# Will this change to a Trainium2 kernel pass its check?

The kernel runs 4 model parts in a row (lintf, samvit, mingru, tinystar) on the 8 cores of one Trainium2 chip. It is written with Tile and Bass and kept as a source tree under src/, which a build step joins into one file. The check builds it, runs it in the instruction-level simulator with the race detector on, and compares the outputs with a reference. The source before the change passes.

## The change

~~~diff
--- a/src/common/elu.py
+++ b/src/common/elu.py
@@ -1,7 +1,7 @@
 from src.common.isa import ALU, FN
-def elu1(p, out, bank, low, grown, mark):
+def elu1(p, out, bank, low, grown, mark, free=None):
     v, half = bank.ap, bank.ap.shape[-1] // 2
-    m = p.act.after(mark).activation(low, v, FN.Relu, scale=-1.0)
+    m = p.act.after(mark, free).activation(low, v, FN.Relu, scale=-1.0)
     for h in (slice(0, half), slice(half, 2 * half)):
         g = p.act.after(m).activation(grown[:, h], low[:, h], FN.Exp, scale=-1.0)
         out_mark = p.dve.after(g).scalar_tensor_tensor(out[:, h], v[:, h], 0.0, grown[:, h], ALU.max, ALU.add)
--- a/src/lintf/attend.py
+++ b/src/lintf/attend.py
@@ -44,5 +44,6 @@
 def stage(p):
     spin(p, 6, 5, p.ident_ready)
     hT = norm(p)
-    return share(p, keys_values(p, hT))
+    kv = keys_values(p, hT)
+    return kv[0], share(p, kv)
 
--- a/src/lintf/mix.py
+++ b/src/lintf/mix.py
@@ -2,31 +2,30 @@
 from src.common.isa import ALU
 from src.common.mm import bias_col, bias_row, chain, cols_by, rows_by
 from src.common.turn import bf16, turn
-from src.common.warm import spin
 from src.lintf import config as C
 ALL = slice(0, 512)
 RESIDUAL = 7
-def queries(p):
+def queries(p, k):
     t, bank = p.t, p.bank[5]
     for j in range(4):
         s = slice(j * 128, j * 128 + 128)
         steps = cols_by(t("l.hT"), t("l.wq"), s) + [bias_col(p, t("l.rows"), C.ROW_Q, s, 128)]
-        m = chain(p, bank.ap[:, s], steps)
-    return elu1(p, t("l.qT").rearrange("p j r -> p (j r)"), bank, t("l.low"), t("l.exp"), m)
+        m = chain(p, bank.ap[:, s], steps, p.stream.mark("l.wq"))
+    return elu1(p, t("l.qT").rearrange("p j r -> p (j r)"), bank, t("l.low"), t("l.exp"), m, k)
 def residual(p):
     t = p.t
-    return chain(p, p.bank[RESIDUAL].ap, [(t("ident"), t("l.x")), bias_row(p, t("l.rows"), C.ROW_O, ALL, 128)], part="first")
-def summed(p):
+    return chain(p, p.bank[RESIDUAL].ap, [(t("ident"), t("l.x")), bias_row(p, t("l.rows"), C.ROW_O, ALL, 128)], p.bank[RESIDUAL].free, part="first")
+def summed(p, states):
     t, bank = p.t, p.bank[6]
     out = bank.ap[:, 0:260]
-    m = chain(p, out, [(t("ident"), t("l.states")[:, s, :]) for s in range(8)])
+    m = chain(p, out, [(t("ident"), t("l.states")[:, s, :]) for s in range(8)], [states.there, bank.free])
     return p.act.after(m).copy(t("l.state").rearrange("p j f -> p (j f)"), out)
 def ratio(p, q, state):
     t, pair = p.t, p.pairs[0]
     for par in range(2):
         lo, out = par * 64, pair[:, par, 0:260].rearrange("p (j f) -> p j f", j=4)
         for j in range(4):
-            lane = p.pe.after(q, state)
+            lane = p.pe.after(q, state, p.bank[par].free)
             m = (lane if j == 3 else lane.quiet).matmul(out[:, j, :], t("l.qT")[lo : lo + 64, j, :], t("l.state")[lo : lo + 64, j, :], start=True, stop=True)
     both = pair[:, :, 0:260].rearrange("p a (j f) -> p a j f", j=4)
     den = t("l.den")
@@ -41,11 +40,10 @@
     b = p.act.after(high).copy(t("l.mT")[:, 2:4, :], src(3))
     p.bank[2].free, p.bank[3].free = a, b
     return [a, b]
-def stage(p):
-    q = queries(p)
+def stage(p, k, states):
+    q = queries(p, k)
     residual(p)
-    spin(p, 4, 12)
-    state = summed(p)
+    state = summed(p, states)
     mT = ratio(p, q, state)
-    return chain(p, p.bank[RESIDUAL].ap, rows_by(p.t("l.mT"), p.t("l.wo"), ALL), mT, part="next")
+    return chain(p, p.bank[RESIDUAL].ap, rows_by(p.t("l.mT"), p.t("l.wo"), ALL), [mT, p.stream.mark("l.wo")], part="next")
 
--- a/src/lintf/mlp.py
+++ b/src/lintf/mlp.py
@@ -24,9 +24,9 @@
 def stage(p, x1):
     t, bank = p.t, p.bank[RESIDUAL]
     p.act.engine.preload_act_table(FN.Gelu_apprx_tanh)
-    spin(p, 4, 7)
+    spin(p, 4, 6)
     h2 = norm(p, x1)
-    hid = up_gelu(p, t("l.hid"), t("l.h2T"), t("l.up"), t("l.cols"), C.BIAS_UP, (0, 1, 2, 3), h2, [p.stream.mark("l.up1", "l.up2", "l.up3")] * 4)
+    hid = up_gelu(p, t("l.hid"), t("l.h2T"), t("l.up"), t("l.cols"), C.BIAS_UP, (0, 1, 2, 3), h2, [p.stream.mark("l.up0", "l.up1", "l.up2", "l.up3")] * 4)
     steps = [(t("l.hid")[:, j, :], t("l.down")[:, j, :], hid[j], p.stream.mark(f"l.down{j // 8}")) for j in range(16)]
     m = chain(p, bank.ap, [bias_row(p, t("l.rows"), C.ROW_DOWN, ALL, 128)] + steps, bank.free, part="next")
     return p.dve.after(m).tensor_copy(t("l.pair")[:, 1, :], bank.ap)
--- a/src/mingru/mlp.py
+++ b/src/mingru/mlp.py
@@ -11,11 +11,10 @@
     return p.bank[RESIDUAL].ap[: C.ROWS, :]
 def early(p):
     t = p.t
-    spin(p, 1, 6)
-    chain(p, residual(p), [(t("m.order"), t("m.y1")[:, 0:512]), bias_row(p, t("m.rows"), 0, ALL, C.ROWS)], part="first")
-def stage(p):
+    chain(p, residual(p), [(t("m.order"), t("m.y1")[:, 0:512]), bias_row(p, t("m.rows"), 0, ALL, C.ROWS)], p.bank[RESIDUAL].free, part="first")
+def stage(p, trail):
     t, rows = p.t, C.ROWS
-    x1 = chain(p, residual(p), rows_by(t("m.gT"), t("m.wo"), ALL), part="next")
+    x1 = chain(p, residual(p), rows_by(t("m.gT"), t("m.wo"), ALL), [trail.there, p.stream.mark("m.wo")], part="next")
     p.stream.through("t.wv", after=x1)
     spin(p, 1, 6)
     root = t("root")[:, 0:1]
@@ -28,7 +27,7 @@
         for b, w in ((gb, t("m.gate")), (ub, t("m.up"))):
             for n in range(4):
                 j = 4 * c + n
-                m = chain(p, p.bank[b].ap[:, n * rows : n * rows + rows], [(w[:, k, j * 128 : j * 128 + 128], t("m.h2T")[:, k, :]) for k in range(4)], h2)
+                m = chain(p, p.bank[b].ap[:, n * rows : n * rows + rows], [(w[:, k, j * 128 : j * 128 + 128], t("m.h2T")[:, k, :]) for k in range(4)], [h2, p.stream.mark("m.gate", "m.up"), p.bank[b].free])
             if b == gb:
                 view = lambda bank: bank.ap[:, 0 : 4 * rows].rearrange("p (n r) -> p n r", n=4)
                 g = p.act.after(m).activation(t("m.sg")[:, 4 * c : 4 * c + 4, :], view(p.bank[gb]), FN.Silu)
--- a/src/mingru/plan.py
+++ b/src/mingru/plan.py
@@ -23,13 +23,13 @@
         ("m.down", (128, 12, 512), BF16),
     ]),
     *pack("act", 0, (A, T), [("m.y1", (64, 768), BF16)]),
-    *pack("act", 2048, (A, G), [
+    *pack("act", 2048, (A, M), [
         ("m.total", (64, 2), F32),
         ("m.junk", (64, 512), BF16),
         ("m.xn", (64, 512), BF16),
         ("m.piece", (128, 4, 48), BF16),
     ]),
-    *pack("act", 5120, (G, G), [
+    *pack("act", 5120, (A, M), [
         ("m.th", (128, 320), F32),
         ("m.keep", (128, 320), F32),
         ("m.feed", (128, 320), F32),
@@ -37,7 +37,7 @@
         ("m.side", (128, 320), F32),
         ("m.g", (128, 8, 40), BF16),
     ]),
-    *pack("act", 2048, (M, T), [
+    *pack("act", 12288, (A, T), [
         ("m.xn2", (40, 512), BF16),
         ("m.h2T", (128, 4, 40), BF16),
         ("m.sg", (128, 12, 40), F32),
--- a/src/mingru/scan.py
+++ b/src/mingru/scan.py
@@ -7,12 +7,12 @@
     p.act.engine.preload_act_table(FN.Silu)
     m = consts.columns(p, t("m.vec"), t("m.cols")[:, 0:2], 7, None, p.act)
     p.pool.after(m).tensor_scalar(t("m.cols")[:, 2:3], t("m.cols")[:, 1:2], C.SHIFT, 0.5, ALU.add, ALU.mult)
-def stage(p):
+def stage(p, pieces):
     t, cols = p.t, p.t("m.cols")
     f, u, y = (p.bank[b].ap[:, 0 : C.LENGTH] for b in (4, 5, 6))
     x = t("m.pieces").rearrange("p r (k m j) -> p k m r j", k=4, j=4)
     over = lambda w: [(w[:, k, :], x[:, k, 0:10, :, :]) for k in range(4)]
-    mf, mu, my = chain(p, f, over(t("m.wf"))), chain(p, u, over(t("m.wu"))), chain(p, y, over(t("m.wy")))
+    mf, mu, my = chain(p, f, over(t("m.wf")), [pieces.there, p.stream.mark("m.wf", "m.wu", "m.wy"), [p.bank[b].free for b in (4, 5, 6)]]), chain(p, u, over(t("m.wu"))), chain(p, y, over(t("m.wy")))
     th, keep, feed, trail, side = (t("m." + n) for n in ("th", "keep", "feed", "trail", "side"))
     a = p.act.after(mf).activation(th, f, FN.Tanh, bias=cols[:, 2:3], scale=0.5)
     k = p.dve.after(a).tensor_scalar(keep, th, 0.5, 0.5, ALU.mult, ALU.add)
--- a/src/mingru/windows.py
+++ b/src/mingru/windows.py
@@ -8,12 +8,12 @@
     p.pool.tensor_tensor(t("m.fold"), ident[:, 0:64], ident[:, 64:128], ALU.add)
     p.pool.tensor_copy(t("m.order")[:, 0 : C.CRIT], ident[:N, C.REST : C.ROWS])
     p.pool.tensor_copy(t("m.order")[:, C.CRIT : C.ROWS], ident[:N, 0 : C.REST])
-def stage(p):
-    t, fold, halves = p.t, p.t("m.fold"), p.t("s.halves")
+def stage(p, halves):
+    t, fold, src = p.t, p.t("m.fold"), p.t("s.halves")
     low, twin, high = p.bank[0], p.bank[1], p.bank[2]
-    a = chain(p, low.ap[:N, :], [(fold, halves[:, 0:512])])
-    b = chain(p, twin.ap[:N, :], [(fold, halves[:, 0:512])])
-    c = chain(p, high.ap[:N, 0:256], [(fold, halves[:, 512:768])])
+    a = chain(p, low.ap[:N, :], [(fold, src[:, 0:512])], halves)
+    b = chain(p, twin.ap[:N, :], [(fold, src[:, 0:512])])
+    c = chain(p, high.ap[:N, 0:256], [(fold, src[:, 512:768])])
     y = p.dve.after(a).tensor_copy(t("m.y1")[:, 0:512], low.ap[:N, :])
     total, root = t("m.total")[:, 0:1], t("m.total")[:, 1:2]
     s = p.act.after(b).activation(t("m.junk"), twin.ap[:N, :], FN.Square, accum_out=total)
@@ -22,8 +22,8 @@
     xn = p.dve.after(y, s).scalar_tensor_tensor(t("m.xn"), t("m.y1")[:, 0:512], root, t("m.ga"), ALU.mult, ALU.mult)
     c = p.act.after(c).copy(t("m.y1")[:, 512:768], high.ap[:N, 0:256])
     (m,) = turn(p, t("m.xn"), (3,), ([0, 1, 2, 3],), xn)
-    src = bf16(p.bank[3])[:, 0 : 4 * N].rearrange("p (k r) -> p k r", k=4)
-    piece = p.dve.after(m).tensor_copy(t("m.piece"), src[:, :, 0 : C.SENT])
+    turned = bf16(p.bank[3])[:, 0 : 4 * N].rearrange("p (k r) -> p k r", k=4)
+    piece = p.dve.after(m).tensor_copy(t("m.piece"), turned[:, :, 0 : C.SENT])
     low.free, twin.free, high.free, p.bank[3].free = y, s, c, piece
-    return piece
+    return piece, c
 
--- a/src/samvit/attend.py
+++ b/src/samvit/attend.py
@@ -4,7 +4,6 @@
 from src.common.mm import bias_row, chain, cols_by, rows_by
 from src.common.norm import centred, statistics
 from src.common.turn import bf16, scaled, turn
-from src.common.warm import spin
 from src.samvit import config as C
 EVEN, ODD = 5, 6
 def prepare(p):
@@ -14,7 +13,6 @@
     p.dve.tensor_scalar(t("s.half")[:2, :], t("s.rows")[:2, :], 0.5, None, ALU.mult)
     for par, b in enumerate((EVEN, ODD)):
         chain(p, p.bank[b].ap[:, 0:384], [(t("flip"), t("s.hank")[:, par::2, :])], part="first")
-    spin(p, 4, 12)
 def norm(p, side):
     t, cols = p.t, p.t("s.cols")
     x = t("s.x").rearrange("p a f -> p (a f)")
--- a/src/samvit/mlp.py
+++ b/src/samvit/mlp.py
@@ -14,12 +14,12 @@
         cols = C.COLS[c]
         steps = [(t("ident"), x[:, C.CHUNKS[c]]), bias_row(p, t("s.rows"), C.ROW_O, cols, 128)]
         steps += [(t("s.mT")[:, k, :], t("s.own")[:, k, cols]) for k in range(3)]
-        chain(p, out, steps, part="first")
-def projected(p):
+        chain(p, out, steps, [p.bank[2].free, p.bank[3].free], part="first")
+def projected(p, heads):
     t = p.t
     other = t("s.other").rearrange("p (k r) -> p k r", k=3)
     for c, out in enumerate(halves(p, RESIDUAL)):
-        x1 = chain(p, out, [(other[:, k, :], t("s.far")[:, k, C.COLS[c]]) for k in range(3)], part="next")
+        x1 = chain(p, out, [(other[:, k, :], t("s.far")[:, k, C.COLS[c]]) for k in range(3)], [heads.there, p.stream.mark("s.far")], part="next")
     return x1
 def norm(p, x1):
     t, cols = p.t, p.t("s.cols")
@@ -37,19 +37,18 @@
         marks.append(m)
     xh = p.act.after(xn).activation(t("s.xh"), row, FN.Copy, scale=0.5)
     return marks, xh
-def stage(p):
+def stage(p, heads):
     t = p.t
     p.act.engine.preload_act_table(FN.Gelu_apprx_tanh)
-    spin(p, 4, 10)
-    x1 = projected(p)
+    x1 = projected(p, heads)
     p.stream.through("t.kn", after=x1)
-    spin(p, 4, 7)
+    spin(p, 4, 6)
     h2, xh = norm(p, x1)
-    hid = up_gelu(p, t("s.hid"), t("s.h2T"), t("s.up"), t("s.cols"), C.BIAS_UP, (0, 1, 6, 7), h2, [None] * 3)
+    hid = up_gelu(p, t("s.hid"), t("s.h2T"), t("s.up"), t("s.cols"), C.BIAS_UP, (0, 1, 6, 7), h2, [p.stream.mark("s.up0", "s.up1", "s.up2")] * 3)
     for c, out in enumerate(halves(p, PARTIAL)):
         steps = [bias_row(p, t("s.half"), C.ROW_DOWN, C.COLS[c], 128)]
         steps += [(t("s.hid")[:, j, :], t("s.down")[:, j, C.COLS[c]], hid[j], p.stream.mark(f"s.down{j // 6}")) for j in range(12)]
-        m = chain(p, out, steps)
+        m = chain(p, out, steps, p.bank[4 + c].free)
         m = p.dve.after(m, xh).tensor_tensor(t("s.part")[:, C.COLS[c]], out, t("s.xh")[:, C.COLS[c]], ALU.add)
     return m
 
--- a/src/samvit/plan.py
+++ b/src/samvit/plan.py
@@ -23,7 +23,7 @@
         ("s.xn", (128, 768), BF16),
         ("s.mT", (128, 3, 128), BF16),
     ]),
-    *pack("act", 4096, (A, A), [
+    *pack("act", 4096, (A, M), [
         ("s.hT", (128, 6, 128), BF16),
         ("s.qT", (128, 3, 128), BF16),
         ("s.kT", (128, 3, 128), BF16),
@@ -33,7 +33,7 @@
         ("s.pr", (128, 2, 3, 128), BF16),
         ("s.prT", (128, 2, 3, 128), BF16),
     ]),
-    *pack("act", 4096, (M, M), [
+    *pack("act", 11392, (A, M), [
         ("s.xh", (128, 768), F32),
         ("s.h2T", (128, 6, 128), BF16),
         ("s.hid", (128, 12, 128), BF16),
--- a/src/schedule.py
+++ b/src/schedule.py
@@ -36,60 +36,52 @@
         fill(p, nc.sync.partition_id())
         side = nc.vector.snap(nc.vector.partition_id() // 4)
         p.gathered = slots.gathered(p)
-        with p.section("l_attend"):
+        with p.section("lintf"):
             p.stream.through("l.up0")
             consts.make(p)
-            mine = l_attend.stage(p)
+            k, mine = l_attend.stage(p)
             states = exchange.gather(p, "states", t("l.states"), t("l.mine").rearrange("p j f -> p (j f)"), mine)
-            p.stream.through("l.down1", after=states.here)
-        with p.section("l_mlp"):
-            p.stream.through("s.own")
-            y = l_mlp.stage(p, l_mix.stage(p))
+            p.stream.through("s.own", after=states.here)
+            y = l_mlp.stage(p, l_mix.stage(p, k, states))
             rows = exchange.swap(p, "rows", t("l.pair")[:, 0, :], t("l.pair")[:, 1, :], y)
             p.stream.through("s.far", after=rows.here)
-        with p.section("s_attend"):
+        with p.section("samvit"):
             s_attend.prepare(p)
             qk, v = s_attend.stage(p, side)
             exchange.gather(p, "y0", p.gathered["y0"], t("l.pair")[:, 1, :], v)
+            m_windows.prepare(p)
             mT = s_scores.stage(p, qk, v)
             heads = exchange.swap(p, "heads", t("s.other"), t("s.mT").rearrange("p j r -> p (j r)"), mT)
             p.stream.through("s.down1", after=heads.here)
-        with p.section("s_mlp"):
-            m_windows.prepare(p)
             s_mlp.early(p)
-            part = s_mlp.stage(p)
-            halves = exchange.scatter(p, "halves", t("s.halves"), t("s.part"), part, "R (m S j) c -> S (R m j) c", m=4, j=4)
-        with p.section("m_scan"):
+            part = s_mlp.stage(p, heads)
+            exchange.scatter(p, "halves", t("s.halves"), t("s.part"), part, "R (m S j) c -> S (R m j) c", m=4, j=4)
+        with p.section("mingru"):
             m_scan.prepare(p)
             t_keys.turn(p, range(0, 6), (4, 5), t_keys.double(p))
-            piece = m_windows.stage(p)
+            piece, y1 = m_windows.stage(p, None)
             pieces = exchange.gather(p, "pieces", t("m.pieces"), t("m.piece").rearrange("p k r -> p (k r)"), piece)
             p.stream.through("m.up", after=pieces.here)
-        with p.section("m_gates"):
             t_keys.turn(p, range(6, 12), (0, 1))
-            g = m_scan.stage(p)
-            exchange.scatter(p, "trail", t("m.gT"), t("m.g"), g)
-            exchange.gather(p, "y1", p.gathered["y1"], t("m.y1"), g)
+            g = m_scan.stage(p, pieces)
+            trail = exchange.scatter(p, "trail", t("m.gT"), t("m.g"), g)
+            exchange.gather(p, "y1", p.gathered["y1"], t("m.y1"), y1)
+            m_mlp.early(p)
+            m_mlp.stage(p, trail)
         outputs.by_rank(p, p.outs[0], p.gathered["y0"])
-        with p.section("m_mlp"):
-            m_mlp.early(p)
-            m_mlp.stage(p)
-        with p.section("t_attend"):
+        outputs.by_fours(p, p.outs[1], p.gathered["y1"], 0, 16, 0)
+        with p.section("tinystar"):
             p.stream.through("t.down")
             t_query.prepare(p)
             q, kv = t_query.stage(p)
             mT = t_attend.stage(p, q, *kv)
             t_mlp.early(p)
             h2 = t_mlp.project(p, mT)
-            exchange.gather(p, "h2s", t("t.h2s"), t("t.h2T").rearrange("p k r -> p (k r)"), h2)
+            h2s = exchange.gather(p, "h2s", t("t.h2s"), t("t.h2T").rearrange("p k r -> p (k r)"), h2)
             exchange.gather(p, "y2", p.gathered["y2"], t("m.y2"), h2)
-        outputs.by_fours(p, p.outs[1], p.gathered["y1"], 0, 16, 0)
+            shares = exchange.scatter(p, "shares", t("t.shares"), t("t.part"), t_mlp.stage(p, h2s), "R p (S c) -> S p R c")
+            exchange.gather(p, "all", t("t.all"), t("t.y"), t_total.stage(p, shares))
         outputs.by_fours(p, p.outs[2], p.gathered["y2"], 7, 3, 0)
         outputs.by_fours(p, p.outs[2], p.gathered["y2"], 0, 7, 3)
-        with p.section("t_mlp"):
-            part = t_mlp.stage(p)
-            exchange.scatter(p, "shares", t("t.shares"), t("t.part"), part, "R p (S c) -> S p R c")
-        with p.section("t_sum"):
-            exchange.gather(p, "all", t("t.all"), t("t.y"), t_total.stage(p))
-        nc.sync.dma_start(out=p.outs[3], in_=t("t.all").rearrange("p s c -> p (s c)"))
+        nc.scalar.dma_start(out=p.outs[3], in_=t("t.all").rearrange("p s c -> p (s c)"))
 
--- a/src/tinystar/mlp.py
+++ b/src/tinystar/mlp.py
@@ -25,13 +25,13 @@
     p.act.engine.preload_act_table(FN.Gelu_apprx_tanh)
     p.act.after(xn).copy(t("t.x1"), row)
     return h2
-def stage(p):
+def stage(p, h2s):
     t = p.t
     x = t("t.h2s").rearrange("p s (k m j) -> p k m s j", k=6, j=4)
-    hid = up_gelu(p, t("t.hid"), x, t("t.up"), t("t.cols"), C.BIAS_UP, (0, 1, 2), None, [None] * 3, per_bank=1)
+    hid = up_gelu(p, t("t.hid"), x, t("t.up"), t("t.cols"), C.BIAS_UP, (0, 1, 2), h2s.there, [p.stream.mark("t.up")] * 3, per_bank=1)
     marks = []
     for c, out in enumerate(banks(p, C.TOTAL)):
-        steps = [(t("t.sel"), t("t.x1")[:, C.COLS[c]]), bias_row(p, t("t.eighth"), C.ROW_DOWN, C.COLS[c], C.TOTAL)] + [(t("t.hid")[:, j, :], t("t.down")[:, j, C.COLS[c]], hid[j]) for j in range(3)]
+        steps = [(t("t.sel"), t("t.x1")[:, C.COLS[c]]), bias_row(p, t("t.eighth"), C.ROW_DOWN, C.COLS[c], C.TOTAL)] + [(t("t.hid")[:, j, :], t("t.down")[:, j, C.COLS[c]], hid[j], p.stream.mark("t.down")) for j in range(3)]
         m = chain(p, out, steps)
         marks.append(p.dve.after(m).tensor_copy(t("t.part")[:, C.COLS[c]], out) if c == 0 else p.act.after(m).copy(t("t.part")[:, C.COLS[c]], out))
     return marks
--- a/src/tinystar/plan.py
+++ b/src/tinystar/plan.py
@@ -26,7 +26,7 @@
         ("t.up", (128, 6, 384), BF16),
         ("t.down", (128, 3, 768), BF16),
     ]),
-    *pack("act", 11520, (A, S), [
+    *pack("act", 2048, (A, S), [
         ("t.xn", (12, 768), BF16),
         ("t.hT", (128, 6, 12), BF16),
         ("t.hf", (128, 6, 12), F32),
--- a/src/tinystar/total.py
+++ b/src/tinystar/total.py
@@ -1,6 +1,6 @@
 from src.common.isa import ALU, X
-def stage(p):
+def stage(p, shares):
     t = p.t
-    m = p.dve.tensor_reduce(t("t.sum"), t("t.shares").rearrange("p r c -> p c r"), X, ALU.add)
+    m = p.dve.after(shares.there).tensor_reduce(t("t.sum"), t("t.shares").rearrange("p r c -> p c r"), X, ALU.add)
     return p.dve.after(m).tensor_copy(t("t.y"), t("t.sum"))
 
~~~

## Review

The change merges sections and replaces section boundaries with explicit marks. Which files make up src/, so that the section and exchange code can be opened?

~~~text
$ wc -l src/*
    1 src/NAME
  206 src/build.py
   51 src/common/arena.py
   36 src/common/consts.py
    9 src/common/elu.py
   32 src/common/exchange.py
   17 src/common/gelu.py
    8 src/common/isa.py
   38 src/common/lanes.py
   16 src/common/mm.py
   16 src/common/norm.py
    7 src/common/outputs.py
   50 src/common/program.py
   16 src/common/slots.py
   46 src/common/stream.py
   20 src/common/turn.py
    8 src/common/warm.py
   47 src/lintf/attend.py
    6 src/lintf/config.py
   20 src/lintf/loads.py
   50 src/lintf/mix.py
   32 src/lintf/mlp.py
   35 src/lintf/plan.py
   16 src/main.py
    7 src/mingru/config.py
   15 src/mingru/loads.py
   38 src/mingru/mlp.py
   47 src/mingru/plan.py
   27 src/mingru/scan.py
   28 src/mingru/windows.py
   52 src/samvit/attend.py
    9 src/samvit/config.py
   24 src/samvit/loads.py
   54 src/samvit/mlp.py
   42 src/samvit/plan.py
   48 src/samvit/scores.py
   94 src/schedule.py
   65 src/tinystar/attend.py
   10 src/tinystar/config.py
   15 src/tinystar/keys.py
   41 src/tinystar/loads.py
   37 src/tinystar/mlp.py
   54 src/tinystar/plan.py
   61 src/tinystar/query.py
    5 src/tinystar/total.py
 1556 total
~~~

The listing names src/common/program.py at 50 lines, likely the holder of sections and banks. What does a section do at its end, and what do the bank free marks hold at its start?

~~~text
$ cat -n src/common/program.py | sed -n '1,50p'
1	from contextlib import contextmanager
2	from src.common.arena import Arena
3	from src.common.lanes import EPOCH, Lane
4	from src.common.stream import Stream
5	class Bank:
6	    def __init__(self, ap):
7	        self.ap, self.free = ap, None
8	class Program:
9	    def __init__(self, tc, ins, outs, plan, stack):
10	        self.tc, self.nc = tc, tc.nc
11	        nc = tc.nc
12	        self.ins = {k: v[tuple(slice(None) for _ in v.shape)] for k, v in ins.items()}
13	        self.outs = [v[:, :] for v in outs]
14	        engines = dict(pe=nc.tensor, act=nc.scalar, dve=nc.vector, pool=nc.gpsimd)
15	        self.lanes = {k: Lane(k, e, tc.alloc_semaphore("lane_" + k)) for k, e in engines.items()}
16	        self.pe, self.act, self.dve, self.pool = (self.lanes[k] for k in engines)
17	        self.arena = Arena(tc, plan, stack)
18	        self.pairs = self.arena.pairs
19	        self.bank = [Bank(self.pairs[i // 2][:, i % 2, :]) for i in range(8)]
20	        self.stream = Stream(self)
21	        self.entered = False
22	    def t(self, name):
23	        return self.arena.ap(name)
24	    @contextmanager
25	    def section(self, name):
26	        done = {}
27	        EPOCH[0] += 1
28	        with self.tc.tile_critical(name=name, done=done):
29	            for lane in self.lanes.values():
30	                lane.begin()
31	            for bank in self.bank:
32	                bank.free = None
33	            self.stream.begin()
34	            self.finished, self.foreign = {}, []
35	            yield
36	            self.stream.finish(done)
37	            for sem, count, ap in self.foreign:
38	                done.setdefault((sem, count), []).append(whole(ap))
39	            for lane in self.lanes.values():
40	                assert lane.covered, f"{name}: the last instructions of {lane.name} raise nothing"
41	                if lane.count:
42	                    late = [whole(a) for n, a in lane.touched.items() if n not in self.finished]
43	                    done.setdefault((lane.sem, lane.count), []).extend(late)
44	            for tensor, mark in self.finished.values():
45	                done.setdefault((mark.sem, mark.count), []).append(tensor)
46	    def finish(self, ap, mark):
47	        self.finished[ap.tensor.name] = (whole(ap), mark)
48	def whole(ap):
49	    t = ap.tensor
50	    return t[tuple(slice(None) for _ in t.shape)]
~~~

The listing names src/common/exchange.py at 32 lines. Which semaphores does each exchange raise, and what do the marks here and there mean?

~~~text
$ cat -n src/common/exchange.py | sed -n '1,32p'
1	from concourse.replica_groups import get_cc_xor_peer_info
2	from src.common.isa import GROUP
3	from src.common.lanes import Mark
4	CORES_PER_NODE = 128
5	class Sent:
6	    def __init__(self, here, there):
7	        self.here, self.there = here, there
8	def _semaphores(p, name):
9	    return [p.tc.alloc_semaphore(f"{name}_{end}", fresh=True) for end in ("in", "out")]
10	def _track(p, arrived, n, dst, sent, m, src):
11	    p.foreign += [(arrived, n, dst), (sent, m, src)]
12	    return Sent(Mark(sent, m), Mark(arrived, n))
13	def _broadcast(p, name, dst, src, ready, **how):
14	    arrived, sent = _semaphores(p, name)
15	    pool = p.pool.after(ready).engine
16	    if not p.entered:
17	        how["bir_kernel_barrier"], p.entered = GROUP, True
18	    trigger = pool.remote_dma_broadcast_einops(dst, src, remote_sem=arrived, local_sem=sent, **how)
19	    return _track(p, arrived, trigger.ins.remote_sem_inc(), dst, sent, pool.remote_dma_broadcast_local_sem_inc, src)
20	def gather(p, name, every, mine, ready):
21	    return _broadcast(p, name, every, mine, ready, repeat="R p f -> S p R f")
22	def scatter(p, name, out, mine, ready, pattern="R p S f -> S p R f", **sizes):
23	    return _broadcast(p, name, out, mine, ready, rearrange=pattern, sizes=sizes or None)
24	def swap(p, name, theirs, mine, ready):
25	    arrived, sent = _semaphores(p, name)
26	    pool = p.nc.gpsimd
27	    for arm in pool.switch_core_id(n=CORES_PER_NODE):
28	        peer = get_cc_xor_peer_info(arm.logical, 4)
29	        pool.wait_ge(ready.sem, ready.count)
30	        pool.remote_dma(theirs, mine, remote_sem=arrived, local_sem=sent, pid=peer.peer_pid, routing_id=peer.peer_routing_id, dma_engine_mask=peer.peer_dma_mask)
31	    n = bin(peer.peer_dma_mask).count("1")
32	    return _track(p, arrived, n, theirs, sent, n, mine)
~~~

Section entry at program.py lines 29 to 34 clears each bank.free and restarts lanes and stream; exchange.py returns here and there marks. How does a lane count its increments, and what does after with a mark or None do?

~~~text
$ cat -n src/common/lanes.py | sed -n '1,38p'
1	EPOCH = [0]
2	class Mark:
3	    def __init__(self, sem, count):
4	        self.sem, self.count, self.epoch = sem, count, EPOCH[0]
5	class Quiet:
6	    def __init__(self, lane):
7	        self.lane = lane
8	    def __getattr__(self, op):
9	        return lambda *args, **how: self.lane.issue(op, False, args, how)
10	class Lane:
11	    def __init__(self, name, engine, sem):
12	        self.name, self.engine, self.sem = name, engine, sem
13	        self.quiet = Quiet(self)
14	        self.begin()
15	    def begin(self):
16	        self.count, self.covered, self.seen, self.touched = 0, True, {}, {}
17	    def after(self, *marks):
18	        for m in marks:
19	            if isinstance(m, (list, tuple)):
20	                self.after(*m)
21	            elif m is not None and m.epoch == EPOCH[0] and self.seen.get(id(m.sem), 0) < m.count:
22	                self.engine.wait_ge(m.sem, m.count)
23	                self.seen[id(m.sem)] = m.count
24	        return self
25	    def issue(self, op, marked, args, how):
26	        for a in (*args, *how.values()):
27	            tensor = getattr(a, "tensor", None)
28	            if tensor is not None and tensor.name not in self.touched:
29	                self.touched[tensor.name] = a
30	        inst = getattr(self.engine, op)(*args, **how)
31	        self.covered = marked
32	        if not marked:
33	            return None
34	        inst.then_inc(self.sem, 1)
35	        self.count += 1
36	        return Mark(self.sem, self.count)
37	    def __getattr__(self, op):
38	        return lambda *args, **how: self.issue(op, True, args, how)
~~~

Lane.after at line 21 drops marks of another epoch. Hazards: lost waits on PSUM banks and exchanges. How does chain place its waits, and in which step does a mark inside a step count?

~~~text
$ cat -n src/common/mm.py | sed -n '1,16p'
1	def chain(p, out, steps, ready=None, part=None):
2	    for i, (a, b, *marks) in enumerate(steps):
3	        last = i == len(steps) - 1
4	        lane = p.pe.after(ready, marks)
5	        m = (lane if last else lane.quiet).matmul(out, a, b, start=part != "next" and i == 0, stop=last, skip_group_check=part is not None)
6	    return m
7	def rows_by(xT, w, cols):
8	    return [(xT[:, k, :], w[:, k, cols]) for k in range(xT.shape[1])]
9	def cols_by(xT, w, cols):
10	    return [(w[:, k, cols], xT[:, k, :]) for k in range(xT.shape[1])]
11	def bias_row(p, stack, i, cols, rows):
12	    n = i + 1
13	    return (p.t("ident")[:n, i : i + 1].to_broadcast([n, rows]), stack[:n, cols])
14	def bias_col(p, stack, i, cols, rows):
15	    n = i + 1
16	    return (stack[:n, cols], p.t("ident")[:n, i : i + 1].to_broadcast([n, rows]))
~~~

mm.py waits only for marks passed to it, and Sent marks carry the epoch of their section. In src/common/gelu.py, which lines name a bank, set free, or define up_gelu?

~~~text
$ grep -rnE 'bank|free|def |after\(|elu|matmul' src/common/gelu.py
3:def up_gelu(p, hid, xT, w, cols, bias, ring, ready, landed, per_bank=PER_BANK):
6:    for g in range(0, tiles, per_bank):
7:        bank = p.bank[ring[(g // per_bank) % len(ring)]]
8:        mine = range(g, min(g + per_bank, tiles))
11:                lane = p.pe.after(ready, landed[g // per_bank], bank.free)
13:                m = (lane if last else lane.quiet).matmul(bank.ap[:, (j - g) * rows : (j - g + 1) * rows], w[:, k, j * 128 : j * 128 + 128], xT[:, k, :], start=k == 0, stop=k == deep - 1)
15:            marks.append(p.act.after(m).activation(hid[:, j, :], bank.ap[:, (j - g) * rows : (j - g + 1) * rows], FN.Gelu_apprx_tanh, bias=cols[:, bias + j : bias + j + 1]))
16:        bank.free = marks[-1]
~~~

gelu.py line 11 waits for ready, landed and bank.free, line 15 gives one ACT mark per tile. In tinystar the new section joins t_mlp.project to t_mlp.stage, where the diff shows t.x1 copied by ACT after xn. What in mlp.py orders the matmul on t.x1, and the PAIR banks, behind that copy?

~~~text
$ cat -n src/tinystar/mlp.py | sed -n '1,37p'
1	from src.common.gelu import up_gelu
2	from src.common.isa import FN
3	from src.common.mm import bias_row, chain, rows_by
4	from src.common.norm import centred, statistics
5	from src.tinystar import config as C
6	from src.tinystar.query import affine, turned
7	B = C.SEQS
8	PAIR = 2
9	def banks(p, rows):
10	    return [p.pairs[PAIR][:rows, 0, :], p.pairs[PAIR][:rows, 1, 0:256]]
11	def early(p):
12	    t = p.t
13	    for c, out in enumerate(banks(p, B)):
14	        steps = [(t("ident")[:B, :B], t("m.y2")[:B, C.CHUNKS[c]]), bias_row(p, t("t.rows"), C.ROW_O, C.COLS[c], B)]
15	        chain(p, out, steps, [p.bank[4].free, p.bank[5].free], part="first")
16	def project(p, mT):
17	    t = p.t
18	    for c, out in enumerate(banks(p, B)):
19	        x1 = chain(p, out, rows_by(t("t.mT"), t("t.wo"), C.COLS[c]), [mT, p.stream.mark("t.wo")], part="next")
20	    row = p.pairs[PAIR][:B, :, :].rearrange("p a f -> p (a f)")[:, 0:768]
21	    root = statistics(p, row, C.COLS, t("stat"), t("mean"), t("root")[:, 0:1], C.EPS, x1)
22	    xn = centred(p, t("t.xn"), row, t("mean"), t("root")[:, 0:1], root)
23	    m, src = turned(p, t("t.xn"), range(6), 1, xn)
24	    h2 = affine(p, t("t.h2T"), src, C.GAIN_M, C.BIAS_M, m)
25	    p.act.engine.preload_act_table(FN.Gelu_apprx_tanh)
26	    p.act.after(xn).copy(t("t.x1"), row)
27	    return h2
28	def stage(p):
29	    t = p.t
30	    x = t("t.h2s").rearrange("p s (k m j) -> p k m s j", k=6, j=4)
31	    hid = up_gelu(p, t("t.hid"), x, t("t.up"), t("t.cols"), C.BIAS_UP, (0, 1, 2), None, [None] * 3, per_bank=1)
32	    marks = []
33	    for c, out in enumerate(banks(p, C.TOTAL)):
34	        steps = [(t("t.sel"), t("t.x1")[:, C.COLS[c]]), bias_row(p, t("t.eighth"), C.ROW_DOWN, C.COLS[c], C.TOTAL)] + [(t("t.hid")[:, j, :], t("t.down")[:, j, C.COLS[c]], hid[j]) for j in range(3)]
35	        m = chain(p, out, steps)
36	        marks.append(p.dve.after(m).tensor_copy(t("t.part")[:, C.COLS[c]], out) if c == 0 else p.act.after(m).copy(t("t.part")[:, C.COLS[c]], out))
37	    return marks
~~~

mlp.py line 26 copies t.x1 on ACT; stage line 34 reads t.x1 in a step without a mark, and line 35 gives chain no ready. The diff adds h2s.there to up_gelu alone. Do turned and affine in query.py put an ACT mark on banks 0, 1 or 2 that covers line 26?

~~~text
$ cat -n src/tinystar/query.py | sed -n '1,61p'
1	from src.common import consts
2	from src.common.isa import ALU, FN
3	from src.common.mm import bias_col, bias_row, chain, cols_by, rows_by
4	from src.common.norm import centred, statistics
5	from src.common.turn import bf16
6	from src.tinystar import config as C
7	B = C.SEQS
8	TILES = (0, 1, 2, 3, 0, 1)
9	def prepare(p):
10	    t, pool = p.t, p.pool
11	    p.cols_t = consts.columns(p, t("t.vec"), t("t.cols"), 7, None, p.act)
12	    pool.tensor_copy(t("t.swap")[:, 0:64], t("ident")[:, 64:128])
13	    pool.tensor_copy(t("t.swap")[:, 64:128], t("ident")[:, 0:64])
14	    pool.tensor_copy(t("t.sel"), t("t.pick"))
15	    p.dve.tensor_scalar(t("t.eighth"), t("t.rows")[0:2, :], 0.125, None, ALU.mult)
16	    p.act.engine.preload_act_table(FN.Exp)
17	    p.zeros = [pool.memset(t("t.qq"), 0.0), pool.memset(t("t.pr")[:, :, 1, 320:384], 0.0)]
18	def affine(p, out, src, gain, bias, mark):
19	    cols, shape = p.t("t.cols"), [128, 6, B]
20	    m = p.dve.after(mark).tensor_tensor(p.t("t.hf"), src, cols[:, gain : gain + 6].rearrange("p (k a) -> p k a", a=1).to_broadcast(shape), ALU.mult)
21	    return p.dve.after(m).tensor_tensor(out, p.t("t.hf"), cols[:, bias : bias + 6].rearrange("p (k a) -> p k a", a=1).to_broadcast(shape), ALU.add)
22	def turned(p, xn, tiles, bank, mark):
23	    dst = bf16(p.bank[bank])[:, 0 : 6 * B]
24	    for n, k in enumerate(tiles):
25	        lane = p.pe.after(mark, p.bank[bank].free)
26	        m = (lane if n == 5 else lane.quiet).transpose(dst[:, n * B : n * B + B], xn[:, k * 128 : k * 128 + 128], p.t("ident")[:B, :B])
27	    return m, dst.rearrange("p (k r) -> p k r", k=6)
28	def stage(p):
29	    t, cols = p.t, p.t("t.cols")
30	    x = t("m.y2")[:B, :]
31	    root = statistics(p, x, C.CHUNKS, t("stat"), t("mean"), t("root")[:, 0:1], C.EPS, None)
32	    xn = centred(p, t("t.xn")[:, 0:512], x, t("mean"), t("root")[:, 0:1], root)
33	    m, src = turned(p, t("t.xn"), TILES, 0, xn)
34	    hT = affine(p, t("t.hT"), src, C.GAIN_A, C.BIAS_A, [m, p.cols_t])
35	    p.bank[0].free = hT
36	    q, qb = None, p.bank[1]
37	    for j in range(6):
38	        q = chain(p, qb.ap[:, j * B : j * B + B], cols_by(t("t.hT"), t("t.wq"), slice(j * 128, j * 128 + 128)), hT)
39	    out = qb.ap[:, 0 : 6 * B].rearrange("p (k r) -> p k r", k=6)
40	    bias = cols[:, C.BIAS_Q : C.BIAS_Q + 6].rearrange("p (k a) -> p k a", a=1).to_broadcast([128, 6, B])
41	    q = p.dve.after(q).tensor_tensor(t("t.hf"), out, bias, ALU.add)
42	    q = p.dve.after(q).tensor_scalar(t("t.qT"), t("t.hf"), C.SCALE, None, ALU.mult)
43	    s = chain(p, p.bank[0].ap[:, 0 : 6 * B], [(t("t.swap"), t("t.qT").rearrange("p k r -> p (k r)"))], [q, p.bank[0].free])
44	    swapped = p.bank[0].ap[:, 0 : 6 * B].rearrange("p (k r) -> p k r", k=6)
45	    marks = []
46	    for lo, even, odd in ((0, t("t.qT"), swapped), (64, swapped, t("t.qT"))):
47	        for first, src in ((0, even), (6, odd)):
48	            dst, part = t("t.qq")[lo : lo + 64, :, first : first + 6], src[lo : lo + 64, :, :].rearrange("p k r -> p r k")
49	            marks.append(p.act.after(s, p.zeros).copy(dst, part) if src is swapped else p.dve.after(s, p.zeros).tensor_copy(dst, part))
50	    p.bank[0].free = marks
51	    return marks, new_entries(p, hT)
52	def new_entries(p, hT):
53	    t, rows = p.t, p.t("t.rows")
54	    kb, vb = p.bank[2], p.bank[3]
55	    wk = t("t.wk").rearrange("p k a e -> p k (a e)")
56	    k = chain(p, kb.ap[:, 0:B], cols_by(t("t.hT"), wk, slice(0, 128)) + [bias_col(p, rows, C.ROW_K, slice(0, 128), B)], hT)
57	    v = chain(p, vb.ap[:B, 0:64], rows_by(t("t.hT"), t("t.wv"), slice(0, 64)) + [bias_row(p, rows, C.ROW_V, slice(0, 64), B)])
58	    k = p.act.after(k).copy(t("t.kT")[64:128, :, 2, 64], kb.ap[64:128, 0:B])
59	    v = p.act.after(v).copy(t("t.vnew"), vb.ap[:B, 0:64])
60	    kb.free = vb.free = v
61	    return k, p.stream.move(t("t.vn")[64:65, :, 5, :], t("t.vnew"), v)
~~~

query.py lines 18 to 27 show affine on DVE and no bank.free set by turned, so nothing there covers the ACT copy at mlp.py line 26. Bank.free values could still name a later ACT mark. Where does src/ set free?

~~~text
$ grep -rnE '\bfree\b.* = |\.free = |x1"\)' src
src/tinystar/query.py:35:    p.bank[0].free = hT
src/tinystar/query.py:50:    p.bank[0].free = marks
src/tinystar/query.py:60:    kb.free = vb.free = v
src/tinystar/mlp.py:26:    p.act.after(xn).copy(t("t.x1"), row)
src/tinystar/mlp.py:34:        steps = [(t("t.sel"), t("t.x1")[:, C.COLS[c]]), bias_row(p, t("t.eighth"), C.ROW_DOWN, C.COLS[c], C.TOTAL)] + [(t("t.hid")[:, j, :], t("t.down")[:, j, C.COLS[c]], hid[j]) for j in range(3)]
src/tinystar/attend.py:22:    p.bank[2 + 2 * g].free = p.bank[3 + 2 * g].free = m
src/tinystar/attend.py:31:    bank.free = p.dve.after(k).tensor_copy(t("t.prT")[:, g, :, :], dst)
src/tinystar/attend.py:47:    p.bank[MIX].free = d
src/tinystar/attend.py:55:    bank.free = d
src/tinystar/keys.py:12:        bank.free = p.dve.after(m).tensor_copy(out, dst) if n % 2 else p.act.after(m).copy(out, dst)
src/samvit/mlp.py:36:        p.bank[bank].free = m
src/samvit/scores.py:18:    bank.free = m
src/samvit/scores.py:36:    bank.free = m
src/samvit/attend.py:31:        p.bank[bank].free = m
src/samvit/attend.py:49:    qb.free, kb.free, vb.free = q, k, v
src/common/arena.py:21:        free = WIDTH[dtype]
src/common/consts.py:35:    p.bank[bank].free = out
src/common/gelu.py:16:        bank.free = marks[-1]
src/common/program.py:7:        self.ap, self.free = ap, None
src/common/program.py:32:                bank.free = None
src/common/elu.py:8:    bank.free = out_mark
src/mingru/windows.py:27:    low.free, twin.free, high.free, p.bank[3].free = y, s, c, piece
src/lintf/mix.py:37:    p.bank[0].free = p.bank[1].free = d
src/lintf/mix.py:42:    p.bank[2].free, p.bank[3].free = a, b
src/lintf/mlp.py:13:    bank.free = xn
src/lintf/mlp.py:21:        p.bank[b].free = m
src/lintf/attend.py:22:        p.bank[bank].free = m
src/lintf/attend.py:34:    vb.free = v
~~~

The free assignments listed for src/ name no mark from mlp.py line 26; gelu.py line 16 sets free only after line 15. So t.x1 reads and PAIR writes look unordered with that copy. The samvit section now joins scores to early and stage. Which banks and which engine do the lines of scores.py use for s.mT?

~~~text
$ cat -n src/samvit/scores.py | sed -n '1,48p'
1	from src.common.isa import ALU, FN, X
2	from src.common.turn import bf16
3	from src.samvit.attend import EVEN, ODD
4	MIX = 7
5	def scores(p, par, qk):
6	    t, lo, bank = p.t, par * 64, p.bank[(EVEN, ODD)[par]]
7	    for j in range(3):
8	        lane = p.pe.after(qk)
9	        m = (lane if j == 2 else lane.quiet).matmul(bank.ap[:, j * 128 : j * 128 + 128], t("s.qT")[lo : lo + 64, j, :], t("s.kT")[lo : lo + 64, j, :], start=False, stop=True, skip_group_check=True)
10	    return m
11	def softmax(p, par, m):
12	    t, bank = p.t, p.bank[(EVEN, ODD)[par]]
13	    s = bank.ap[:, 0:384].rearrange("p (j r) -> p j r", j=3)
14	    top, total, pr = t("s.top")[:, par, :], t("s.sum")[:, par, :], t("s.pr")[:, par, :, :]
15	    m = p.dve.after(m).tensor_reduce(top, s, X, ALU.max, negate=True)
16	    for j in range(3):
17	        m = p.act.after(m).activation(pr[:, j, :], s[:, j, :], FN.Exp, bias=top[:, j : j + 1], accum_out=total[:, j : j + 1])
18	    bank.free = m
19	    return m
20	def normalise(p, par, m):
21	    t = p.t
22	    total, pr = t("s.sum")[:, par, :], t("s.pr")[:, par, :, :]
23	    m = p.dve.after(m).reciprocal(total, total)
24	    marks = [p.dve.after(m).tensor_scalar(pr[:, j, :], pr[:, j, :], total[:, j : j + 1], None, ALU.mult) for j in range(3)]
25	    return marks
26	def mixed(p, par, marks, v):
27	    t, lo, bank = p.t, par * 64, p.bank[par]
28	    dst = bf16(bank)[:, 0:384].rearrange("p (j r) -> p j r", j=3)
29	    for j in range(3):
30	        lane = p.pe.after(marks[j], bank.free)
31	        m = (lane if j == 2 else lane.quiet).transpose(dst[:, j, :], t("s.pr")[:, par, j, :], t("ident"))
32	    if par == 0:
33	        m = p.dve.after(m).tensor_copy(t("s.prT")[:, par, :, :], dst)
34	    else:
35	        m = p.act.after(m).copy(t("s.prT")[:, par, :, :], dst)
36	    bank.free = m
37	    return m
38	def stage(p, qk, v):
39	    t, out = p.t, p.bank[MIX].ap[:, 0:384].rearrange("p (j r) -> p j r", j=3)
40	    raw = [scores(p, par, qk) for par in range(2)]
41	    raised = [softmax(p, par, raw[par]) for par in range(2)]
42	    turned = [mixed(p, par, normalise(p, par, raised[par]), v) for par in range(2)]
43	    for par in range(2):
44	        for j in range(3):
45	            lane = p.pe.after(turned[par], v, p.bank[MIX].free)
46	            last = par == 1 and j == 2
47	            m = (lane if last else lane.quiet).matmul(out[par * 64 : par * 64 + 64, j, :], t("s.v")[:, 2 * j + par, :], t("s.prT")[:, par, j, :], start=True, stop=True)
48	    return p.dve.after(m).tensor_copy(t("s.mT"), out)
~~~

The scores file sets bank.free at lines 18 and 36. Which PSUM pairs do RESIDUAL and PARTIAL in samvit/mlp.py name, and what waits do norm and stage put before reuse?

~~~text
$ cat -n src/samvit/mlp.py | sed -n '1,54p'
1	from src.common.gelu import up_gelu
2	from src.common.isa import ALU, FN
3	from src.common.mm import bias_row, chain
4	from src.common.norm import centred, statistics
5	from src.common.turn import bf16, scaled, turn
6	from src.common.warm import spin
7	from src.samvit import config as C
8	RESIDUAL, PARTIAL = 1, 2
9	def halves(p, pair):
10	    return [p.pairs[pair][:, 0, :], p.pairs[pair][:, 1, 0:256]]
11	def early(p):
12	    t, x = p.t, p.t("s.x").rearrange("p a f -> p (a f)")
13	    for c, out in enumerate(halves(p, RESIDUAL)):
14	        cols = C.COLS[c]
15	        steps = [(t("ident"), x[:, C.CHUNKS[c]]), bias_row(p, t("s.rows"), C.ROW_O, cols, 128)]
16	        steps += [(t("s.mT")[:, k, :], t("s.own")[:, k, cols]) for k in range(3)]
17	        chain(p, out, steps, part="first")
18	def projected(p):
19	    t = p.t
20	    other = t("s.other").rearrange("p (k r) -> p k r", k=3)
21	    for c, out in enumerate(halves(p, RESIDUAL)):
22	        x1 = chain(p, out, [(other[:, k, :], t("s.far")[:, k, C.COLS[c]]) for k in range(3)], part="next")
23	    return x1
24	def norm(p, x1):
25	    t, cols = p.t, p.t("s.cols")
26	    row = p.pairs[RESIDUAL][:, :, :].rearrange("p a f -> p (a f)")[:, 0:768]
27	    root = statistics(p, row, C.COLS, t("stat"), t("mean"), t("root")[:, 0:1], C.EPS, x1)
28	    xn = centred(p, t("s.xn"), row, t("mean"), t("root")[:, 0:1], root)
29	    turned = turn(p, t("s.xn"), (0, 6), ([0, 1, 2], [3, 4, 5]), xn)
30	    marks = []
31	    for lane, bank, m0, first in ((p.dve, 0, turned[0], 0), (p.act, 6, turned[1], 3)):
32	        for n in range(3):
33	            k = first + n
34	            m = scaled(p, lane, t("s.h2T")[:, k, :], bf16(p.bank[bank])[:, n * 128 : n * 128 + 128],
35	                       cols[:, C.GAIN_M + k : C.GAIN_M + k + 1], cols[:, C.BIAS_M + k : C.BIAS_M + k + 1], m0)
36	        p.bank[bank].free = m
37	        marks.append(m)
38	    xh = p.act.after(xn).activation(t("s.xh"), row, FN.Copy, scale=0.5)
39	    return marks, xh
40	def stage(p):
41	    t = p.t
42	    p.act.engine.preload_act_table(FN.Gelu_apprx_tanh)
43	    spin(p, 4, 10)
44	    x1 = projected(p)
45	    p.stream.through("t.kn", after=x1)
46	    spin(p, 4, 7)
47	    h2, xh = norm(p, x1)
48	    hid = up_gelu(p, t("s.hid"), t("s.h2T"), t("s.up"), t("s.cols"), C.BIAS_UP, (0, 1, 6, 7), h2, [None] * 3)
49	    for c, out in enumerate(halves(p, PARTIAL)):
50	        steps = [bias_row(p, t("s.half"), C.ROW_DOWN, C.COLS[c], 128)]
51	        steps += [(t("s.hid")[:, j, :], t("s.down")[:, j, C.COLS[c]], hid[j], p.stream.mark(f"s.down{j // 6}")) for j in range(12)]
52	        m = chain(p, out, steps)
53	        m = p.dve.after(m, xh).tensor_tensor(t("s.part")[:, C.COLS[c]], out, t("s.xh")[:, C.COLS[c]], ALU.add)
54	    return m
~~~

In samvit, scores.py line 48 writes s.mT on DVE, while early takes pair 1 and passes chain the marks bank[2].free and bank[3].free alone. Do the marks that samvit/attend.py sets on banks 2 and 3 precede that write?

~~~text
$ cat -n src/samvit/attend.py | sed -n '1,52p'
1	from concourse import bass
2	from src.common import consts
3	from src.common.isa import ALU, FN
4	from src.common.mm import bias_row, chain, cols_by, rows_by
5	from src.common.norm import centred, statistics
6	from src.common.turn import bf16, scaled, turn
7	from src.common.warm import spin
8	from src.samvit import config as C
9	EVEN, ODD = 5, 6
10	def prepare(p):
11	    t = p.t
12	    p.act.engine.preload_act_table(FN.Exp)
13	    p.cols_s = consts.columns(p, t("s.vec"), t("s.cols"), 7, None, p.act)
14	    p.dve.tensor_scalar(t("s.half")[:2, :], t("s.rows")[:2, :], 0.5, None, ALU.mult)
15	    for par, b in enumerate((EVEN, ODD)):
16	        chain(p, p.bank[b].ap[:, 0:384], [(t("flip"), t("s.hank")[:, par::2, :])], part="first")
17	    spin(p, 4, 12)
18	def norm(p, side):
19	    t, cols = p.t, p.t("s.cols")
20	    x = t("s.x").rearrange("p a f -> p (a f)")
21	    m = p.dve.tensor_copy(t("s.x"), t("l.pair")[:, bass.ds(side, 1), :])
22	    root = statistics(p, x, C.CHUNKS, t("stat"), t("mean"), t("root")[:, 0:1], C.EPS, m)
23	    xn = centred(p, t("s.xn")[:, 0:512], x, t("mean"), t("root")[:, 0:1], root)
24	    low, high = turn(p, t("s.xn")[:, 0:512], (0, 1), ([0, 1], [2, 3]), xn)
25	    marks = []
26	    for lane, bank, turned, tiles in ((p.dve, 0, low, (0, 4, 1, 5)), (p.act, 1, high, (2, 3))):
27	        for i in tiles:
28	            n = i % 4 - 2 * bank
29	            m = scaled(p, lane, t("s.hT")[:, i, :], bf16(p.bank[bank])[:, n * 128 : n * 128 + 128],
30	                       cols[:, C.GAIN_A + i : C.GAIN_A + i + 1], cols[:, C.BIAS_A + i : C.BIAS_A + i + 1], [turned, p.cols_s])
31	        p.bank[bank].free = m
32	        marks.append(m)
33	    return marks
34	def project(p, hT):
35	    t, cols = p.t, p.t("s.cols")
36	    qb, kb, vb = p.bank[2], p.bank[3], p.bank[4]
37	    for j in range(3):
38	        s = slice(j * 128, j * 128 + 128)
39	        q = chain(p, qb.ap[:, s], cols_by(t("s.hT"), t("s.wq"), s), hT)
40	    for j in range(3):
41	        s = slice(j * 128, j * 128 + 128)
42	        k = chain(p, kb.ap[:, s], cols_by(t("s.hT"), t("s.wk"), s))
43	    v = chain(p, vb.ap[:, 0:384], rows_by(t("s.hT"), t("s.wv"), slice(0, 384)) + [bias_row(p, t("s.rows"), C.ROW_V, slice(0, 384), 128)])
44	    for j in range(3):
45	        s = slice(j * 128, j * 128 + 128)
46	        q = p.dve.after(q).tensor_scalar(t("s.qT")[:, j, :], qb.ap[:, s], cols[:, C.BIAS_Q + j : C.BIAS_Q + j + 1], C.SCALE, ALU.add, ALU.mult)
47	        k = p.act.after(k).activation(t("s.kT")[:, j, :], kb.ap[:, s], FN.Identity, bias=cols[:, C.BIAS_K + j : C.BIAS_K + j + 1])
48	    v = p.dve.after(v).tensor_copy(t("s.v"), vb.ap[:, 0:384].rearrange("p (h f) -> p h f", h=6))
49	    qb.free, kb.free, vb.free = q, k, v
50	    return [q, k], v
51	def stage(p, side):
52	    return project(p, norm(p, side))
~~~

The marks on banks 2 and 3 (samvit/attend.py lines 46, 47 and 49) are the query and key reads, which precede the DVE write of s.mT at scores.py line 48. So the s.mT read in early has no covering wait, and t.x1 has none either. What does the check report for the changed kernel?

## Verdict

1. The change merges ten sections into four. Formerly a section boundary stood between samvit scores and early, and between tinystar project and stage; now no boundary stands there, and accesses by different engines rest on the marks that are passed.
2. Likely fires: s.mT. DVE writes it at samvit/scores.py line 48. early (samvit/mlp.py line 16) reads it on PE and now waits for bank[2].free and bank[3].free, which are the older q and k marks of samvit/attend.py lines 46 to 49. The returned mark mT goes to the swap alone; PE has no wait for it before early reads s.mT.
3. Likely fires: t.x1 and pair 2. ACT copies pair 2 into t.x1 at tinystar/mlp.py line 26. The first step at line 34 reads t.x1 and overwrites pair 2. h2s.there follows h2, a DVE mark; hid[j] guards later steps; no free mark that PE waits for before that step covers line 26.
4. Open: spin in warm.py, the load lists, outputs.py and Tile's cross-section waits were not read.
5. Steps 2 and 3 weigh most: unordered accesses, so a data race is likely reported.

Forecast: data race.

## The check

~~~text
tile_stack_lintf_samvit_mingru_tinystar.py: 43 modules, 1381 lines
E   concourse.bass_interp.WorkerRaceCondition: Worker process crashed during simulation: 1 (exit code 1), 2 (exit code 1), 3 (exit code 1), 4 (exit code 1), 5 (exit code 1), 6 (exit code 1), 7 (exit code 1), 8 (exit code 1)
E   Worker 1 raised bass_rust.RaceCondition: Single-core race (core 0)
E   READ(timed_kernel/s.mT_1111) without proper synchronization with prior op WRITE(timed_kernel/s.mT_1111) which is DVE instruction #49, but this READ is only synchronized with DVE instructions through #48.
E   Prior Instruction I-1112 : DVE TensorCopy wait:S[lane_pe]>=43 out=[dt.bfloat16@timed_kernel/s.mT_1111_set:[[384, 128], [1, 384]]] in=[dt.float32@pair3_set+512:[[1024, 128], [1, 384]]]  update:S[lane_dve]++1 layer=timed_kernel
E   Current Instruction I-1508 :  PE Matmult wait:S[load19]>=16 out=[dt.float32@pair1_set:[[1024, 128], [1, 512]]] in=[dt.bfloat16@timed_kernel/s.own_135_set:[[2304, 128], [1, 512]], dt.bfloat16@timed_kernel/s.mT_1111_set:[[384, 128], [1, 128]]] start_tensor_calc=False stop_tensor_calc=False tile_size=(128, 128) tile_position=(0, 0)  layer=timed_kernel
E   Prior WRITE AP: PhysicalAccessPattern(ap=[[384, 128], [1, 384]], offset=0, dtype=dt.bfloat16, dynamic_ap_info=None, memref='timed_kernel/s.mT_1111', memsetref='timed_kernel/s.mT_1111_set', shape_register=None, bass_ap=None)
E   Current READ AP: PhysicalAccessPattern(ap=[[384, 128], [1, 128]], offset=0, dtype=dt.bfloat16, dynamic_ap_info=None, memref='timed_kernel/s.mT_1111', memsetref='timed_kernel/s.mT_1111_set', shape_register=None, bass_ap=None)
E   Shadow view of prior WRITE:523
E   Shadow view of current READ:49
E   Prior Instruction Traceback:
E     File "test_sim_stack_lintf_samvit_mingru_tinystar.py", line 1161, in test_tile_stack_lintf_samvit_mingru_tinystar
E       _rtest()
E     File "test_sim_stack_lintf_samvit_mingru_tinystar.py", line 867, in test_tile_stack_lintf_samvit_mingru_tinystar
E       _ret = tile_stack_lintf_samvit_mingru_tinystar_kernel(tc, ins, outs)
E     File "src/main.py:16, in tile_stack_lintf_samvit_mingru_tinystar_kernel
E       schedule__run(tc, ins, outs)
E     File "src/schedule.py:53, in schedule__run
E       mT = samvit_scores__stage(p, qk, v)
E     File "src/samvit/scores.py:48, in samvit_scores__stage
E       return p.dve.after(m).tensor_copy(t("s.mT"), out)
E     File "src/common/lanes.py:38, in <lambda>
E       return lambda *args, **how: self.issue(op, True, args, how)
E     File "src/common/lanes.py:30, in issue
E       inst = getattr(self.engine, op)(*args, **how)
E   Current Instruction Traceback:
E     File "test_sim_stack_lintf_samvit_mingru_tinystar.py", line 1161, in test_tile_stack_lintf_samvit_mingru_tinystar
E       _rtest()
E     File "test_sim_stack_lintf_samvit_mingru_tinystar.py", line 867, in test_tile_stack_lintf_samvit_mingru_tinystar
E       _ret = tile_stack_lintf_samvit_mingru_tinystar_kernel(tc, ins, outs)
E     File "src/main.py:16, in tile_stack_lintf_samvit_mingru_tinystar_kernel
E       schedule__run(tc, ins, outs)
E     File "src/schedule.py:56, in schedule__run
E       samvit_mlp__early(p)
E     File "src/samvit/mlp.py:17, in samvit_mlp__early
E       common_mm__chain(p, out, steps, [p.bank[2].free, p.bank[3].free], part="first")
E     File "src/common/mm.py:5, in common_mm__chain
E       m = (lane if last else lane.quiet).matmul(out, a, b, start=part != "next" and i == 0, stop=last, skip_group_check=part is not None)
E     File "src/common/lanes.py:9, in <lambda>
E       return lambda *args, **how: self.lane.issue(op, False, args, how)
E     File "src/common/lanes.py:30, in issue
E       inst = getattr(self.engine, op)(*args, **how)
E   caused by RuntimeError: in instruction I-1508: OpDebugInfo(OpDebugInfoData { op_name: None, tensorizer_id: None, filename: Some("tile_stack_lintf_samvit_mingru_tinystar.py"), lineno: Some(94), bass_funcname: Some("common_lanes__Lane.issue"), kernel_name: Some("test_tile_stack_lintf_samvit_mingru_tinystar:timed_kernel"), 
E   (The other workers' errors are in this exception's `raised`, and on stderr.)
1 failed
~~~

## Finding the cause

The check reports a data race on s.mT: READ on PE through chain at samvit/mlp.py line 17 against the DVE write at scores.py line 48. Spin was left open. Which bank does spin in src/common/warm.py write, and does it wait for bank.free?

~~~text
$ cat -n src/common/warm.py | sed -n '1,8p'
1	def spin(p, bank, count, after=None):
2	    ident = p.t("ident")
3	    wide = ident.rearrange("p (a n) -> p a n", a=1).to_broadcast([128, 4, 128])
4	    out = p.bank[bank].ap.rearrange("p (a n) -> p a n", a=4)
5	    for i in range(count):
6	        lane = p.pe.after(after, p.bank[bank].free)
7	        m = (lane if i == count - 1 else lane.quiet).matmul(out, ident, wide, start=True, stop=True)
8	    return m
~~~

warm.py line 6 makes spin wait for bank.free. The report names s.mT; t.x1 lacks a mark in the same manner. Does the kernel pass once both marks reach the PE steps that read the two tiles?

The detector names a PE read of s.mT (samvit/mlp.py line 17, through chain) against the DVE write at samvit/scores.py line 48: PE is synchronized with DVE through instruction 48, and the write is 49. The change put scores and early into one section, which removed the boundary between them, and the only marks early passes are bank[2].free and bank[3].free, the older q and k marks; the printed wait for load19 is no wait for DVE. The mark mT goes to the swap alone. The same merge in tinystar leaves t.x1 and pair 2 open: ACT copies at tinystar/mlp.py line 26, the first step in stage has no mark, and h2s.there follows a DVE mark; that race is likely the next one reported. The patch gives each reading step its producer's mark.

~~~diff
--- a/src/samvit/mlp.py
+++ b/src/samvit/mlp.py
@@ -8,12 +8,12 @@
 RESIDUAL, PARTIAL = 1, 2
 def halves(p, pair):
     return [p.pairs[pair][:, 0, :], p.pairs[pair][:, 1, 0:256]]
-def early(p):
+def early(p, mT):
     t, x = p.t, p.t("s.x").rearrange("p a f -> p (a f)")
     for c, out in enumerate(halves(p, RESIDUAL)):
         cols = C.COLS[c]
         steps = [(t("ident"), x[:, C.CHUNKS[c]]), bias_row(p, t("s.rows"), C.ROW_O, cols, 128)]
-        steps += [(t("s.mT")[:, k, :], t("s.own")[:, k, cols]) for k in range(3)]
+        steps += [(t("s.mT")[:, k, :], t("s.own")[:, k, cols], mT) for k in range(3)]
         chain(p, out, steps, [p.bank[2].free, p.bank[3].free], part="first")
 def projected(p, heads):
     t = p.t
--- a/src/schedule.py
+++ b/src/schedule.py
@@ -53,7 +53,7 @@
             mT = s_scores.stage(p, qk, v)
             heads = exchange.swap(p, "heads", t("s.other"), t("s.mT").rearrange("p j r -> p (j r)"), mT)
             p.stream.through("s.down1", after=heads.here)
-            s_mlp.early(p)
+            s_mlp.early(p, mT)
             part = s_mlp.stage(p, heads)
             exchange.scatter(p, "halves", t("s.halves"), t("s.part"), part, "R (m S j) c -> S (R m j) c", m=4, j=4)
         with p.section("mingru"):
@@ -76,10 +76,10 @@
             q, kv = t_query.stage(p)
             mT = t_attend.stage(p, q, *kv)
             t_mlp.early(p)
-            h2 = t_mlp.project(p, mT)
+            h2, x1 = t_mlp.project(p, mT)
             h2s = exchange.gather(p, "h2s", t("t.h2s"), t("t.h2T").rearrange("p k r -> p (k r)"), h2)
             exchange.gather(p, "y2", p.gathered["y2"], t("m.y2"), h2)
-            shares = exchange.scatter(p, "shares", t("t.shares"), t("t.part"), t_mlp.stage(p, h2s), "R p (S c) -> S p R c")
+            shares = exchange.scatter(p, "shares", t("t.shares"), t("t.part"), t_mlp.stage(p, h2s, x1), "R p (S c) -> S p R c")
             exchange.gather(p, "all", t("t.all"), t("t.y"), t_total.stage(p, shares))
         outputs.by_fours(p, p.outs[2], p.gathered["y2"], 7, 3, 0)
         outputs.by_fours(p, p.outs[2], p.gathered["y2"], 0, 7, 3)
--- a/src/tinystar/mlp.py
+++ b/src/tinystar/mlp.py
@@ -23,15 +23,15 @@
     m, src = turned(p, t("t.xn"), range(6), 1, xn)
     h2 = affine(p, t("t.h2T"), src, C.GAIN_M, C.BIAS_M, m)
     p.act.engine.preload_act_table(FN.Gelu_apprx_tanh)
-    p.act.after(xn).copy(t("t.x1"), row)
-    return h2
-def stage(p, h2s):
+    x1 = p.act.after(xn).copy(t("t.x1"), row)
+    return h2, x1
+def stage(p, h2s, x1):
     t = p.t
     x = t("t.h2s").rearrange("p s (k m j) -> p k m s j", k=6, j=4)
     hid = up_gelu(p, t("t.hid"), x, t("t.up"), t("t.cols"), C.BIAS_UP, (0, 1, 2), h2s.there, [p.stream.mark("t.up")] * 3, per_bank=1)
     marks = []
     for c, out in enumerate(banks(p, C.TOTAL)):
-        steps = [(t("t.sel"), t("t.x1")[:, C.COLS[c]]), bias_row(p, t("t.eighth"), C.ROW_DOWN, C.COLS[c], C.TOTAL)] + [(t("t.hid")[:, j, :], t("t.down")[:, j, C.COLS[c]], hid[j], p.stream.mark("t.down")) for j in range(3)]
+        steps = [(t("t.sel"), t("t.x1")[:, C.COLS[c]], x1), bias_row(p, t("t.eighth"), C.ROW_DOWN, C.COLS[c], C.TOTAL)] + [(t("t.hid")[:, j, :], t("t.down")[:, j, C.COLS[c]], hid[j], p.stream.mark("t.down")) for j in range(3)]
         m = chain(p, out, steps)
         marks.append(p.dve.after(m).tensor_copy(t("t.part")[:, C.COLS[c]], out) if c == 0 else p.act.after(m).copy(t("t.part")[:, C.COLS[c]], out))
     return marks
~~~

The race on s.mT should be gone, since PE waits for the DVE mark before the steps that read it, and the t.x1 steps wait for the ACT copy. The check likely passes; load lists and outputs.py were not read, so another unordered pair remains possible.

~~~text
tile_stack_lintf_samvit_mingru_tinystar.py: 43 modules, 1381 lines
Relative error of output 0 in the simulator: 2.728e-03
Relative error of output 1 in the simulator: 4.133e-03
Relative error of output 2 in the simulator: 5.144e-03
Relative error of output 3 in the simulator: 6.153e-03
1 passed
~~~

The fix was run again with one part left out at a time (lines of the changed kernel):
- src/samvit/mlp.py:11: needed; without it: E   TypeError: samvit_mlp__early() takes 1 positional argument but 2 were given
- src/samvit/mlp.py:16: needed; without it: E   concourse.bass_interp.WorkerRaceCondition: Worker process crashed during simulation: 1 (exit code 1), 2 (exit code 1), 3 (exit code 1), 4 (exit code 1), 5 (exit code 1), 6 (exit code 1), 7 (exit c
- src/schedule.py:56: needed; without it: E   TypeError: samvit_mlp__early() missing 1 required positional argument: 'mT'
- src/schedule.py:79: needed; without it: E   NameError: name 'x1' is not defined
- src/schedule.py:82: needed; without it: E   TypeError: tinystar_mlp__stage() missing 1 required positional argument: 'x1'
- src/tinystar/mlp.py:26: needed; without it: E   TypeError: cannot unpack non-iterable common_lanes__Mark object
- src/tinystar/mlp.py:34: needed; without it: E   concourse.bass_interp.WorkerRaceCondition: Worker process crashed during simulation: 1 (exit code 1), 2 (exit code 1), 3 (exit code 1), 4 (exit code 1), 5 (exit code 1), 6 (exit code 1), 7 (exit c

## Why

In src/schedule.py the change puts s_scores.stage and s_mlp.early, formerly in two sections, into one. DVE writes s.mT at src/samvit/scores.py line 48; early reads it on PE and passes only older marks, of banks 2 and 3. The check's RaceCondition names this pair: the read was synchronized with DVE through instruction 48, the write is 49. Likewise, ACT fills t.x1 at src/tinystar/mlp.py line 26, and the first step at line 34 reads it with no mark. With both marks passed, the check passed; leaving out either gave WorkerRaceCondition, but those cut-off messages name no tile, so t.x1 is not separated from its PSUM pair.

The check passed with a section boundary or the producer's mark between each of these writes and its PE read, and reported a race when at least one read had neither.

Read before the verdict: src/common/program.py:1-50, src/common/exchange.py:1-32, src/common/lanes.py:1-38, src/common/mm.py:1-16, src/tinystar/mlp.py:1-37, src/tinystar/query.py:1-61, src/samvit/scores.py:1-48, src/samvit/mlp.py:1-54, src/samvit/attend.py:1-52.
